# Will this change to a Trainium2 kernel pass its check?

The kernel runs 3 model parts in a row (beit, dsv2, gptneo) on the 8 cores of one Trainium2 chip. It is written with Tile and Bass and kept as a source tree under src/, which a build step joins into one file. The check builds it, runs it in the instruction-level simulator with the race detector on, and compares the outputs with a reference. The source before the change passes.

## The change

~~~diff
--- a/src/beit/finish.py
+++ b/src/beit/finish.py
@@ -15,5 +15,5 @@
     sb, (group, own) = env.sb, place(t)
     every = sb["dsv2.hT"][:, :, :, own] if group == 0 else sb["beit.y0_all"][:]
     to = env.outs[0][t * 128 : (t + 1) * 128, :]
-    return output.rows(env, every, sb[f"beit.y_flat{t % 2}"], sb[f"beit.y_rows{t % 2}"], to)
+    return output.rows(env, every, sb[f"beit.y_flat{t % 2}"], sb[f"beit.y_rows{t}"], to)
 
--- a/src/beit/plan.py
+++ b/src/beit/plan.py
@@ -29,12 +29,12 @@
     Buf("beit.w_down", (MT, D), BF, "start", "dsv2.hand"),
     *(Buf(f"beit.part{t}", (D,), BF, "beit.ffn", "dsv2.hand") for t in range(TT)),
     *(Buf(f"beit.yT{g}", (KT, (b - a) * SHARE), BF, "beit.ffn", "dsv2.experts") for g, (a, b) in enumerate(GROUPS)),
-    *(Buf(f"beit.y_flat{i}", (KT, 128), BF, "dsv2.experts", "neo.cache") for i in range(2)),
-    *(Buf(f"beit.y_rows{i}", (D,), BF, "dsv2.experts", "neo.cache") for i in range(2)),
+    *(Buf(f"beit.y_flat{i}", (KT, 128), BF, "dsv2.attention", "dsv2.norm") for i in range(2)),
+    *(Buf(f"beit.y_rows{t}", (D,), BF, "dsv2.attention", "dsv2.norm") for t in range(TT)),
     Buf("beit.mix_all", (TT, 128), BF, "beit.qkv", "dsv2.hand"),
     *(Buf(f"beit.h2T_all{t}", (8, KT, SHARE), BF, "beit.qkv", "dsv2.hand") for t in range(TT)),
     Buf("beit.parts", (TT, D), BF, "beit.qkv", "dsv2.hand"),
-    Buf("beit.y0_all", (8, KT, SHARE), BF, "dsv2.attention", "dsv2.experts"),
+    Buf("beit.y0_all", (8, KT, SHARE), BF, "dsv2.attention", "dsv2.norm"),
 ]
 LANDING_LATE = ("beit.y0_all",)
 LANDING = ("beit.mix_all", *(f"beit.h2T_all{t}" for t in range(TT)), "beit.parts")
--- a/src/common/output.py
+++ b/src/common/output.py
@@ -7,10 +7,12 @@
     nc.vector.tensor_copy(order[:, :, :half], every[:, :, :half])
     nc.scalar.copy(order[:, :, half:], every[:, :, half:])
     yield
-    for j in range(0, blocks, 8):
+    yield from turned(env, lambda j: flat[:, j, :], out, to)
+def turned(env, columns, out, to):
+    for j in range(0, out.shape[1] // 128, 8):
         ps = env.ps.take(TURN, (8, 128), BF)
         for i in range(8):
-            nc.tensor.transpose(ps[:, i, :], flat[:, j + i, :], env.k["eye"])
+            env.nc.tensor.transpose(ps[:, i, :], columns(j + i), env.k["eye"])
         env.evac.copy(out[:, j * 128 : (j + 8) * 128], ps[:].rearrange("p j f -> p (j f)"))
         yield
     env.store(to, out[:])
--- a/src/dsv2/finish.py
+++ b/src/dsv2/finish.py
@@ -4,11 +4,13 @@
 def run(env, a):
     nc, sb, y = env.nc, env.sb, env.sb[f"dsv2.yT{a}"]
     ps = reduce.columns(env, sb["dsv2.parts"][:, a], KT)
-    nc.vector.tensor_tensor(y[:], ps[:], sb["dsv2.x2T"][:, a], ALU.add)
-    env.ex.gather(sb[f"dsv2.y_all{a}"][:], y[:], "R p j t -> S p R j t")
+    nc.vector.tensor_tensor(y[:].rearrange("p t j -> p j t"), ps[:], sb["dsv2.x2T"][:, a], ALU.add)
+    env.ex.gather(everyone(env, a), y[:], "R p t j -> S p R t j")
     yield
+def everyone(env, a):
+    return env.sb[f"dsv2.h2T_all{a}"][:].rearrange("p r j t -> p r (j t)").rearrange("p r (t j) -> p r t j", j=KT)
 def rows(env, a):
-    sb = env.sb
     to = env.outs[1][a * 128 : (a + 1) * 128, :]
-    return output.rows(env, sb[f"dsv2.y_all{a}"][:], sb[f"dsv2.y_flat{a}"], sb[f"dsv2.y_rows{a % 2}"], to)
+    tokens = everyone(env, a).rearrange("p r t j -> p (r t) j")
+    return output.turned(env, lambda j: tokens[:, :, j], env.sb[f"dsv2.y_rows{a % 2}"], to)
 
--- a/src/dsv2/plan.py
+++ b/src/dsv2/plan.py
@@ -40,17 +40,15 @@
     *(Buf(f"dsv2.{n}{i}", (128,), BF, "dsv2.experts", "neo.attention") for n in ("silu", "lifted") for i in range(3)),
     *(Buf(f"dsv2.hid{a}", (MT, 128), BF, "dsv2.experts", "neo.last" if a == 1 else LAST[a]) for a in range(TT)),
     Buf("dsv2.w_down", (MT, D), BF, "dsv2.experts", "neo.attention"),
-    *(Buf(f"dsv2.yT{a}", (KT, SHARE), BF, "dsv2.experts", "end") for a in range(TT)),
-    *(Buf(f"dsv2.y_flat{a}", (KT, 128), BF, "neo.last", "end") for a in range(TT)),
+    *(Buf(f"dsv2.yT{a}", (SHARE, KT), BF, "dsv2.experts", "end") for a in range(TT)),
     *(Buf(f"dsv2.y_rows{i}", (D,), BF, "neo.last", "end") for i in range(2)),
-    Buf("dsv2.hT", (8, KH, OWN), BF, "beit.qkv", "dsv2.experts"),
+    Buf("dsv2.hT", (8, KH, OWN), BF, "beit.qkv", "dsv2.norm"),
     Buf("dsv2.latT", (8, BLOCKS, OWN), BF, "beit.qkv", "dsv2.attention"),
-    *(Buf(f"dsv2.y_all{a}", (8, KT, SHARE), BF, "dsv2.attention", "end") for a in range(TT)),
     Buf("dsv2.parts", (TT, D), BF, "dsv2.attention", "end"),
-    *(Buf(f"dsv2.h2T_all{a}", (8, KT, SHARE), BF, "dsv2.attention", LAST[a]) for a in range(TT)),
+    *(Buf(f"dsv2.h2T_all{a}", (8, KT, SHARE), BF, "dsv2.attention", "end") for a in range(TT)),
 ]
 HANDED = ("dsv2.hT", "dsv2.latT")
-LANDING = ("dsv2.parts", *(f"dsv2.y_all{a}" for a in range(TT)), *(f"dsv2.h2T_all{a}" for a in range(TT)))
+LANDING = ("dsv2.parts", *(f"dsv2.h2T_all{a}" for a in range(TT)))
 def loads(env):
     ins = env.ins
     whole = lambda tile: tile[:]
--- a/src/gptneo/norm.py
+++ b/src/gptneo/norm.py
@@ -1,7 +1,8 @@
 from src.common import norms
+from src.dsv2.finish import everyone
 from src.gptneo.config import B, EPS
 def rows_before(env):
-    return env.sb["dsv2.y_all2"][:, 7]
+    return everyone(env, 2)[:, 7].rearrange("p t j -> p j t")
 def run(env):
     env.vec.turn("neo")
     x = rows_before(env)
--- a/src/gptneo/plan.py
+++ b/src/gptneo/plan.py
@@ -7,9 +7,9 @@
     *vectors.bufs("neo", VECTORS, "neo.attention", "dsv2.attention"),
     Buf("neo.k_past", (B, HEADS, DH), BF, "dsv2.experts", "neo.attention"),
     Buf("neo.kT", (HEADS, B, PAST), BF, "neo.attention", "neo.attention"),
-    *(Buf(f"neo.w_{n}", (KT, HEADS * DH), BF, "neo.cache", "neo.attention") for n in "qkv"),
-    Buf("neo.v_past", (B, HEADS, DH), BF, "neo.last", "neo.attention"),
-    Buf("neo.w_o", (HEADS, D), BF, "neo.cache", "neo.attention"),
+    *(Buf(f"neo.w_{n}", (KT, HEADS * DH), BF, "dsv2.experts", "neo.attention") for n in "qkv"),
+    Buf("neo.v_past", (B, HEADS, DH), BF, "dsv2.experts", "neo.attention"),
+    Buf("neo.w_o", (HEADS, D), BF, "dsv2.experts", "neo.attention"),
     Buf("neo.b_o", (QUARTER,), BF, "dsv2.attention", "end"),
     Buf("neo.hT", (KT, B), BF, "neo.cache", "neo.attention"),
     Buf("neo.q", (PAIRS,), BF, "neo.attention", "neo.attention"),
@@ -34,9 +34,9 @@
     cache = lambda ap: ap.rearrange("b h r e -> r b h e")
     out = [load._replace(at="w4") for load in vectors.loads("neo", VECTORS, ins)]
     out += [Load("neo.k_past", whole, cache(ins["gptneo_k_past"][:, :, :, :]), at="w5")]
-    out += [Load(f"neo.w_{n}", whole, blocks(ins[f"gptneo_w_{n}"][:, :])) for n in "qkv"]
-    out.append(Load("neo.v_past", whole, cache(ins["gptneo_v_past"][:, :, :, :])))
-    out.append(Load("neo.w_o", whole, blocks(ins["gptneo_w_o"][:, :])))
+    out += [Load(f"neo.w_{n}", whole, blocks(ins[f"gptneo_w_{n}"][:, :]), at="w5") for n in "qkv"]
+    out.append(Load("neo.v_past", whole, cache(ins["gptneo_v_past"][:, :, :, :]), at="w5"))
+    out.append(Load("neo.w_o", whole, blocks(ins["gptneo_w_o"][:, :]), at="w5"))
     for c in range(4):
         quarter = ins["gptneo_b_o"][c * QUARTER : (c + 1) * QUARTER]
         out.append(Load("neo.b_o", lambda tile, c=c: tile[32 * c : 32 * c + B], quarter.partition_broadcast(B), at="w4"))
--- a/src/schedule.py
+++ b/src/schedule.py
@@ -70,63 +70,74 @@
     env.phase("dsv2.attention")
     landing = [env.sb[n] for n in (*beit_plan.LANDING_LATE, *dsv2_plan.LANDING, *neo_plan.LANDING)]
     with env.ex.open("dsv2", landing, 14):
-        norms_left = second_attention(env)
-        last_attention(env, *experts(env, norms_left))
+        last_attention(env, experts(env, second_attention(env)))
 def second_attention(env):
     stages = (dsv2_query.run, dsv2_lift.run, dsv2_attention.run, dsv2_project.run, dsv2_project.norm)
     Q, L, A, P, N = ([stage(env, a) for a in range(3)] for stage in stages)
+    first = [beit_finish.rows(env, t) for t in range(4)]
+    beit_finish.send_first(env)
+    steps(*first[1:])
     steps(*Q)
     steps(L[0], Q[0], A[0])
     env.stream.issue("w4", env.marks["dsv2.lift"])
-    steps(L[1], A[0], L[2], A[0], Q[2], P[0], A[2], Q[1], A[2], A[1], A[2])
+    steps(L[1], A[0], L[2], A[0], Q[2], P[0], A[2], Q[1], first[1], A[2], A[1], first[2], A[2])
     env.phase("dsv2.norm")
-    steps(N[0], A[1], N[0])
+    steps(first[0], N[0], A[1], N[0])
     env.tc.no_sync_barrier()
-    steps(P[2], A[1], P[1])
+    steps(P[2], first[3], A[1], first[0], P[1])
+    run_all(*first)
     return N
 def experts(env, N):
     stages = (dsv2_experts.up, dsv2_experts.down, dsv2_finish.run)
     U, D, F = ((lambda a, *columns, stage=stage: stage(env, a, *columns)) for stage in stages)
+    barrier = env.tc.no_sync_barrier
     env.phase("dsv2.experts")
     run_all(U(0, range(0, 2)))
     steps(N[2])
-    env.tc.no_sync_barrier()
+    barrier()
     run_all(U(0, range(2, 4)), N[2])
-    env.tc.no_sync_barrier()
+    barrier()
     env.stream.issue("w5", env.marks["dsv2.norm.last"])
-    run_all(U(0, range(4, 7)), N[1])
-    beit_finish.send_first(env)
-    first = [beit_finish.rows(env, t) for t in range(4)]
-    steps(first[1], first[2])
-    run_all(U(2), D(0))
+    run_all(U(0, range(4, 6)))
+    steps(N[1])
+    barrier()
+    run_all(U(0, range(6, 7)), N[1])
+    barrier()
+    run_all(U(2), D(2))
+    dsv2_experts.send(env, 2)
+    run_all(D(0))
     dsv2_experts.send(env, 0)
-    steps(first[1], first[2])
-    steps(first[1], first[2], first[3], first[0])
-    run_all(D(2))
-    dsv2_experts.send(env, 2)
-    run_all(first[3], first[0])
-    env.phase("neo.cache", env.marks["dsv2_up2"])
+    barrier()
+    env.phase("neo.cache")
+    run_all(F(2))
+    barrier()
+    run_all(U(1, range(0, 4)))
+    barrier()
+    norm = neo_norm.run(env)
     run_all(F(0))
-    env.tc.no_sync_barrier()
-    run_all(U(1), F(2))
-    norms.load_tables(env, env.marks["dsv2_up1"])
+    steps(norm, norm)
+    barrier()
+    run_all(U(1, range(4, 6)))
+    norms.load_tables(env, env.marks["dsv2_up1.last"])
+    steps(norm)
+    barrier()
+    run_all(U(1, range(6, 7)))
+    barrier()
+    norms.load_tables(env, env.marks["dsv2_up1.last"])
     env.phase("neo.last")
-    second = [dsv2_finish.rows(env, a) for a in range(3)]
-    steps(second[0])
-    run_all(D(1))
+    run_all(norm, D(1))
     dsv2_experts.send(env, 1)
-    return second, F(1)
-def last_attention(env, second, finish):
+    return F(1)
+def last_attention(env, finish):
+    rows = [dsv2_finish.rows(env, a) for a in range(3)]
     env.phase("neo.attention")
-    run_all(second[0])
-    weave(neo_norm.run(env), neo_cache.run(env))
+    run_all(neo_cache.run(env), neo_qkv.run(env))
     attention = neo_attention.run(env)
-    run_all(neo_qkv.run(env))
     steps(attention, attention)
     run_all(finish, attention, neo_project.run(env), neo_finish.base(env))
-    run_all(second[2])
+    run_all(rows[2], rows[0])
     env.tc.no_sync_barrier()
-    run_all(second[1], neo_finish.run(env))
+    run_all(rows[1], neo_finish.run(env))
 def run(env):
     with env.tc.manual_schedule(engines={ENG.PE, ENG.Pool}):
         first_half(env)
~~~

## Review

The change moves buffers, reorders the schedule and reuses dsv2.h2T_all as the landing tile of the second output. The first question is how src/schedule.py orders phases, streams, exchanges and barriers before the change.

~~~text
$ cat -n src/schedule.py | sed -n '1,80p'
1	from src.beit import attention as beit_attention
2	from src.beit import ffn as beit_ffn
3	from src.beit import finish as beit_finish
4	from src.beit import norm as beit_norm
5	from src.beit import plan as beit_plan
6	from src.beit import project as beit_project
7	from src.beit import qkv as beit_qkv
8	from src.beit.config import ORDER
9	from src.common import norms, warm
10	from src.common.order import pipeline, steps, weave
11	from src.common.order import run as run_all
12	from src.common.types import ENG
13	from src.dsv2 import attention as dsv2_attention
14	from src.dsv2 import experts as dsv2_experts
15	from src.dsv2 import finish as dsv2_finish
16	from src.dsv2 import fold as dsv2_fold
17	from src.dsv2 import hand as dsv2_hand
18	from src.dsv2 import lift as dsv2_lift
19	from src.dsv2 import plan as dsv2_plan
20	from src.dsv2 import project as dsv2_project
21	from src.dsv2 import query as dsv2_query
22	from src.gptneo import attention as neo_attention
23	from src.gptneo import cache as neo_cache
24	from src.gptneo import finish as neo_finish
25	from src.gptneo import norm as neo_norm
26	from src.gptneo import plan as neo_plan
27	from src.gptneo import project as neo_project
28	from src.gptneo import qkv as neo_qkv
29	PHASES = [
30	    "start", "beit.qkv", "beit.attention", "beit.ffn", "dsv2.hand", "dsv2.attention", "dsv2.norm",
31	    "dsv2.experts", "neo.cache", "neo.last", "neo.attention", "end",
32	]
33	def first_half(env):
34	    env.phase("start")
35	    norms.load_tables(env)
36	    warm.spin(env, 34)
37	    env.stream.issue("s1")
38	    env.load_own([*beit_plan.own_loads(env), *dsv2_plan.own_loads(env)])
39	    env.stream.issue("s2")
40	    env.stream.issue("small")
41	    env.phase("beit.qkv")
42	    with env.ex.open("beit", [env.sb[n] for n in (*beit_plan.LANDING, *dsv2_plan.HANDED)], 14):
43	        weave(beit_norm.run(env), beit_qkv.run(env))
44	        env.phase("beit.attention")
45	        env.stream.issue("s3")
46	        attention = [beit_attention.run(env, t) for t in ORDER]
47	        next(attention[0])
48	        beit_qkv.values(env)
49	        pipeline(attention)
50	        beit_norm.own(env)
51	        beit_project.fold_bias(env)
52	        warm.spin(env, 6)
53	        run_all(beit_project.run(env, 0), beit_project.run(env, 1))
54	        env.tc.no_sync_barrier()
55	        env.phase("beit.ffn")
56	        env.vec.turn("dsv2")
57	        dsv2_fold.tables(env)
58	        dsv2_fold.run(env)
59	        U = lambda t: beit_ffn.run(env, t)
60	        F = lambda t: beit_finish.run(env, t)
61	        warm.spin(env, 4)
62	        pipeline([U(1), U(2), U(3)])
63	        env.stream.issue("w2", env.marks["beit.up1"])
64	        env.phase("dsv2.hand")
65	        weave(F(1), U(0))
66	        norms.load_tables(env, env.marks["beit.up0.last"])
67	        run_all(F(2), F(3), dsv2_hand.run(env), F(0))
68	        warm.spin(env, 8)
69	def second_half(env):
70	    env.phase("dsv2.attention")
71	    landing = [env.sb[n] for n in (*beit_plan.LANDING_LATE, *dsv2_plan.LANDING, *neo_plan.LANDING)]
72	    with env.ex.open("dsv2", landing, 14):
73	        norms_left = second_attention(env)
74	        last_attention(env, *experts(env, norms_left))
75	def second_attention(env):
76	    stages = (dsv2_query.run, dsv2_lift.run, dsv2_attention.run, dsv2_project.run, dsv2_project.norm)
77	    Q, L, A, P, N = ([stage(env, a) for a in range(3)] for stage in stages)
78	    steps(*Q)
79	    steps(L[0], Q[0], A[0])
80	    env.stream.issue("w4", env.marks["dsv2.lift"])
~~~

The lines show the first half in order and two exchanges opened with count 14 each; the second half, which the change reorders, follows. The question now is where and how the rest of the second half runs, and the mark names it passes.

~~~text
$ cat -n src/schedule.py | sed -n '80,140p'
80	    env.stream.issue("w4", env.marks["dsv2.lift"])
81	    steps(L[1], A[0], L[2], A[0], Q[2], P[0], A[2], Q[1], A[2], A[1], A[2])
82	    env.phase("dsv2.norm")
83	    steps(N[0], A[1], N[0])
84	    env.tc.no_sync_barrier()
85	    steps(P[2], A[1], P[1])
86	    return N
87	def experts(env, N):
88	    stages = (dsv2_experts.up, dsv2_experts.down, dsv2_finish.run)
89	    U, D, F = ((lambda a, *columns, stage=stage: stage(env, a, *columns)) for stage in stages)
90	    env.phase("dsv2.experts")
91	    run_all(U(0, range(0, 2)))
92	    steps(N[2])
93	    env.tc.no_sync_barrier()
94	    run_all(U(0, range(2, 4)), N[2])
95	    env.tc.no_sync_barrier()
96	    env.stream.issue("w5", env.marks["dsv2.norm.last"])
97	    run_all(U(0, range(4, 7)), N[1])
98	    beit_finish.send_first(env)
99	    first = [beit_finish.rows(env, t) for t in range(4)]
100	    steps(first[1], first[2])
101	    run_all(U(2), D(0))
102	    dsv2_experts.send(env, 0)
103	    steps(first[1], first[2])
104	    steps(first[1], first[2], first[3], first[0])
105	    run_all(D(2))
106	    dsv2_experts.send(env, 2)
107	    run_all(first[3], first[0])
108	    env.phase("neo.cache", env.marks["dsv2_up2"])
109	    run_all(F(0))
110	    env.tc.no_sync_barrier()
111	    run_all(U(1), F(2))
112	    norms.load_tables(env, env.marks["dsv2_up1"])
113	    env.phase("neo.last")
114	    second = [dsv2_finish.rows(env, a) for a in range(3)]
115	    steps(second[0])
116	    run_all(D(1))
117	    dsv2_experts.send(env, 1)
118	    return second, F(1)
119	def last_attention(env, second, finish):
120	    env.phase("neo.attention")
121	    run_all(second[0])
122	    weave(neo_norm.run(env), neo_cache.run(env))
123	    attention = neo_attention.run(env)
124	    run_all(neo_qkv.run(env))
125	    steps(attention, attention)
126	    run_all(finish, attention, neo_project.run(env), neo_finish.base(env))
127	    run_all(second[2])
128	    env.tc.no_sync_barrier()
129	    run_all(second[1], neo_finish.run(env))
130	def run(env):
131	    with env.tc.manual_schedule(engines={ENG.PE, ENG.Pool}):
132	        first_half(env)
133	        second_half(env)
~~~

src/schedule.py imports steps, pipeline, weave and run from src/common/order.py. The question is what each does when a generator is exhausted or partly advanced.

~~~text
$ cat -n src/common/order.py | sed -n '1,40p'
1	from concourse import mybir
2	SYNC, LATER = (
3	    mybir.DependencyInfo(c, mybir.DependencyReason.DATA) for c in (mybir.DependencyClass.Sync, mybir.DependencyClass.NoSync)
4	)
5	def after(tc, late, early, info=SYNC):
6	    tc.add_manual_dep(late, getattr(early.ins, "name", None) or early.name, info)
7	def run(*threads):
8	    for thread in threads:
9	        for _ in thread:
10	            pass
11	def steps(*threads):
12	    for thread in threads:
13	        next(thread, None)
14	def pipeline(threads, lag=1):
15	    active, threads, step = [], list(threads), 0
16	    while active or threads:
17	        if threads and step % lag == 0:
18	            active.insert(0, threads.pop(0))
19	        active = [t for t in active if next(t, active) is not active]
20	        step += 1
21	def weave(*threads):
22	    active = list(threads)
23	    while active:
24	        active = [t for t in active if next(t, active) is not active]
25	def chain(*threads):
26	    for thread in threads:
27	        yield from thread
~~~

The question is where env, exchange and phase are defined.

~~~text
$ grep -rnE 'def (phase|open|gather|send|load_own|store|take)|marks|class Env|class Ex' src
src/schedule.py:63:        env.stream.issue("w2", env.marks["beit.up1"])
src/schedule.py:66:        norms.load_tables(env, env.marks["beit.up0.last"])
src/schedule.py:80:    env.stream.issue("w4", env.marks["dsv2.lift"])
src/schedule.py:96:    env.stream.issue("w5", env.marks["dsv2.norm.last"])
src/schedule.py:108:    env.phase("neo.cache", env.marks["dsv2_up2"])
src/schedule.py:112:    norms.load_tables(env, env.marks["dsv2_up1"])
src/common/banks.py:10:    def take(self, ring, shape, dtype=F32, rows=P):
src/common/pipes.py:8:    def take(self):
src/common/env.py:2:class Env:
src/common/env.py:6:        self.marks = {}
src/common/env.py:8:        self.marks.setdefault(name, inst)
src/common/env.py:9:        self.marks[f"{name}.last"] = inst
src/common/env.py:10:    def phase(self, name, gate=None):
src/common/env.py:13:    def store(self, to, src):
src/common/env.py:15:    def load_own(self, items):
src/common/exchange.py:2:class Exchange:
src/common/exchange.py:5:    def open(self, name, landing, count):
src/common/exchange.py:13:    def gather(self, dst, src, pattern, hold=False):
src/beit/finish.py:12:def send_first(env):
src/dsv2/experts.py:26:def send(env, a):
~~~

The grep placed open and gather in src/common/exchange.py. The question is how the exchange opens, gathers and counts its arrivals.

~~~text
$ cat -n src/common/exchange.py | sed -n '1,80p'
1	from src.common.types import ALL
2	class Exchange:
3	    def __init__(self, tc):
4	        self.tc, self.handle, self.next = tc, None, 0
5	    def open(self, name, landing, count):
6	        return Opened(self, name, [t[:] for t in landing], count)
7	    def _send(self, dst, src, hold=False, **pattern):
8	        sem = self.handle.sems[self.next]
9	        self.next += 1
10	        with self.tc.high_priority():
11	            inc = self.handle.remote_dma_broadcast_einops(dst, src, remote_sem=sem, **pattern)
12	        return self.handle.wait_inc(sem, inc, acquire=[dst], block_collective=hold)
13	    def gather(self, dst, src, pattern, hold=False):
14	        return self._send(dst, src, hold, repeat=pattern)
15	    def swap(self, dst, src, pattern):
16	        return self._send(dst, src, rearrange=pattern)
17	class Opened:
18	    def __init__(self, exchange, name, landing, count):
19	        self.exchange = exchange
20	        self.context = exchange.tc.collective(replica_groups=ALL, shared_outs=landing, sems=count, stream=name)
21	    def __enter__(self):
22	        self.exchange.handle, self.exchange.next = self.context.__enter__(), 0
23	    def __exit__(self, *error):
24	        self.exchange.handle = None
25	        return self.context.__exit__(*error)
~~~

The change reorders the calls of experts.up, down and send. The question is which tiles and marks they read and write.

~~~text
$ cat -n src/dsv2/experts.py | sed -n '1,60p'
1	from src.common import pipes
2	from src.common.banks import HIGH
3	from src.common.types import ACT
4	from src.dsv2.config import EXPERT, HID, KT, MT
5	SIZES = [min(128, HID - m * 128) for m in range(MT)]
6	def up(env, a, columns=range(MT)):
7	    sb, here, acts = env.sb, slice(a * 128, (a + 1) * 128), env.sb[f"dsv2.h2T_all{a}"]
8	    block = lambda w: lambda m: [(w[:, j, m * 128 : m * 128 + SIZES[m]], acts[:, :, j, :]) for j in range(KT)]
9	    def factors(m):
10	        if m * 128 >= EXPERT:
11	            return None
12	        return sb["dsv2.gate" if m * 128 + SIZES[m] <= EXPERT else "dsv2.gate_mixed"]
13	    weight = lambda m: factors(m) and factors(m)[:, here]
14	    scratch = [(sb[f"dsv2.silu{i}"], sb[f"dsv2.lifted{i}"]) for i in range(3)]
15	    weigh = {f.tensor.name: f for f in map(factors, columns) if f}.values()
16	    hid, gate, lift = sb[f"dsv2.hid{a}"], sb["dsv2.w_gate"], sb["dsv2.w_up"]
17	    sizes = {m: SIZES[m] for m in columns}
18	    pipes.gated(
19	        env, f"dsv2_up{a}", hid, sizes, block(gate), block(lift), ACT.Silu, weight, scratch, (acts, gate, lift), weigh
20	    )
21	    yield
22	def down(env, a):
23	    sb, part, hid, w = env.sb, env.sb[f"dsv2.part{a}"], env.sb[f"dsv2.hid{a}"], env.sb["dsv2.w_down"]
24	    pipes.rows(env, f"dsv2_down{a}", part, lambda cols: [(hid[:n, m, :], w[:n, m, cols]) for m, n in enumerate(SIZES)], (hid, w), ring=HIGH)
25	    yield
26	def send(env, a):
27	    sb, part = env.sb, env.sb[f"dsv2.part{a}"]
28	    env.ex.swap(sb["dsv2.parts"][:, a], part[:], "R (S t) n -> S (R t) n")
~~~

The change moves the first output's rows into dsv2.attention and dsv2.norm. The question is how src/beit/finish.py sends beit.y0_all.

~~~text
$ cat -n src/beit/finish.py | sed -n '1,30p'
1	from src.beit.config import KT, place
2	from src.common import output, reduce
3	from src.common.types import ALU, F32, SHARE
4	def run(env, t):
5	    nc, sb = env.nc, env.sb
6	    ps = reduce.columns(env, sb["beit.parts"][:, t], KT)
7	    y = env.small.tile([128, KT, SHARE], F32, name="y")
8	    env.mark(f"beit.finish{t}", nc.vector.tensor_tensor(y[:], ps[:], env.vec.spread("beit.ls_m", SHARE), ALU.mult))
9	    group, own = place(t)
10	    nc.vector.tensor_tensor(sb[f"beit.yT{group}"][:, :, own], y[:], sb["beit.base_m"][:, :, t * SHARE : (t + 1) * SHARE], ALU.add)
11	    yield
12	def send_first(env):
13	    env.ex.gather(env.sb["beit.y0_all"][:], env.sb["beit.yT1"][:], "R p j t -> S p R j t")
14	def rows(env, t):
15	    sb, (group, own) = env.sb, place(t)
16	    every = sb["dsv2.hT"][:, :, :, own] if group == 0 else sb["beit.y0_all"][:]
17	    to = env.outs[0][t * 128 : (t + 1) * 128, :]
18	    return output.rows(env, every, sb[f"beit.y_flat{t % 2}"], sb[f"beit.y_rows{t % 2}"], to)
~~~

src/beit/finish.py line 18 gives tiles t and t plus 2 the same beit.y_flat, and the change starts first[1], first[2] and first[3] together. The question is whether the first step of output.rows already writes that flat tile.

~~~text
$ cat -n src/common/output.py | sed -n '1,25p'
1	from src.common.banks import TURN
2	from src.common.types import BF
3	def rows(env, every, flat, out, to):
4	    nc, blocks = env.nc, flat.shape[1]
5	    order = flat[:].rearrange("p j (r t) -> p r j t", r=8)
6	    half = blocks // 2
7	    nc.vector.tensor_copy(order[:, :, :half], every[:, :, :half])
8	    nc.scalar.copy(order[:, :, half:], every[:, :, half:])
9	    yield
10	    for j in range(0, blocks, 8):
11	        ps = env.ps.take(TURN, (8, 128), BF)
12	        for i in range(8):
13	            nc.tensor.transpose(ps[:, i, :], flat[:, j + i, :], env.k["eye"])
14	        env.evac.copy(out[:, j * 128 : (j + 8) * 128], ps[:].rearrange("p j f -> p (j f)"))
15	        yield
16	    env.store(to, out[:])
~~~

src/beit/finish.py imports KT and place from src/beit/config.py. The question is what place, GROUPS and KT are, and the value of D.

~~~text
$ cat -n src/beit/config.py | sed -n '1,20p'
1	from src.common.types import SHARE, WAY8
2	T, D, FF = 512, 1024, 4096 // 8
3	HEADS, DH = 2, 64
4	KT, TT, MT = D // 128, T // 128, FF // 128
5	OWN = 64
6	EPS = 1e-6
7	SCALE = 0.125
8	SPAN = 1023 - 127
9	ORDER = (1, 2, 3, 0)
10	GROUPS = ((1, 4), (0, 1))
11	def place(t):
12	    g = next(g for g, (first, last) in enumerate(GROUPS) if first <= t < last)
13	    at = (t - GROUPS[g][0]) * SHARE
14	    return g, slice(at, at + SHARE)
15	SPEC = {
16	    "beit_w_q": (None, WAY8), "beit_w_k": (None, WAY8), "beit_w_v": (None, WAY8),
17	    "beit_b_q": (WAY8,), "beit_b_k": (WAY8,), "beit_pos_bias": (WAY8, None),
18	    "beit_w_up": (None, WAY8), "beit_b_up": (WAY8,), "beit_w_down": (WAY8, None),
19	}
20	VECTORS = [
~~~

beit/config.py gives KT of 8, so one step of rows transposes all eight blocks. The changed U calls pass ranges of columns into pipes.gated. The question is how src/common/pipes.py takes banks, semaphores and marks per call.

~~~text
$ cat -n src/common/pipes.py | sed -n '1,80p'
1	from src.common.banks import WIDE
2	from src.common.types import ALU
3	SETS = 3
4	class Pipes:
5	    def __init__(self, tc):
6	        self.sets = [[tc.alloc_semaphore(f"pipe{i}_{n}") for n in ("pe", "act", "dve")] for i in range(SETS)]
7	        self.turn = 0
8	    def take(self):
9	        self.turn += 1
10	        return self.sets[self.turn % SETS]
11	def products(nc, out, pairs):
12	    for i, (lhsT, rhs) in enumerate(pairs):
13	        last = nc.tensor.matmul(out, lhsT=lhsT, rhs=rhs, start=i == 0, stop=i == len(pairs) - 1)
14	    return last
15	def whole(tile):
16	    return tile[:] if tile.shape[0] == 128 else tile.tensor.ap()
17	def rows(env, name, part, pairs, reads, rows=128, ring=WIDE):
18	    nc, (pe, act, dve) = env.nc, env.pipes.take()
19	    chunks = [slice(c, c + 512) for c in range(0, part.shape[1], 512)]
20	    banks = [env.ps.take(ring, (512,), rows=rows) for _ in chunks]
21	    sides = ((nc.vector, nc.vector.tensor_copy, dve), (nc.scalar, nc.scalar.copy, act))
22	    n = len(chunks)
23	    done = {(sides[i % 2][2], i // 2 + 1): [whole(bank)] for i, bank in enumerate(banks)}
24	    done[pe, n] = [*map(whole, reads)]
25	    for i in (n - 1, n - 2):
26	        done[sides[i % 2][2], i // 2 + 1].append(whole(part))
27	    with env.tc.tile_critical(name=name, done=done):
28	        for i, (cols, bank) in enumerate(zip(chunks, banks)):
29	            products(nc, bank[:], pairs(cols)).then_inc(pe, 1)
30	            engine, copy, count = sides[i % 2]
31	            engine.wait_ge(pe, i + 1)
32	            copy(part[:, cols], bank[:]).then_inc(count, 1)
33	def gated(env, name, hid, sizes, gates, ups, act_func, weights, scratch, reads, weigh):
34	    nc, (pe, act, dve), count = env.nc, env.pipes.take(), len(sizes)
35	    banks = [[env.ps.take(WIDE, (128,)) for _ in range(2)] for _ in range(len(WIDE) // 2)]
36	    scratch = scratch[:count]
37	    done = {(pe, 2 * count): [*map(whole, reads)], (act, count): []}
38	    for used in (banks, scratch):
39	        for m in range(max(0, count - len(used)), count):
40	            done.setdefault((dve, 2 * (m + 1)), []).extend(map(whole, used[m % len(used)]))
41	    done[dve, 2 * count].extend(map(whole, (hid, *weigh)))
42	    with env.tc.tile_critical(name=name, done=done) as section:
43	        env.mark(name, section)
44	        for m, (block, n) in enumerate(sizes.items()):
45	            (gate, up), (silu, lifted) = banks[m % len(banks)], scratch[m % len(scratch)]
46	            if m >= len(banks):
47	                nc.tensor.wait_ge(dve, 2 * (m - len(banks) + 1))
48	            products(nc, gate[:n], gates(block)).then_inc(pe, 1)
49	            products(nc, up[:n], ups(block)).then_inc(pe, 1)
50	            nc.scalar.wait_ge(pe, 2 * m + 1)
51	            if m >= len(scratch):
52	                nc.scalar.wait_ge(dve, 2 * (m - len(scratch) + 1))
53	            nc.scalar.activation(silu[:n], gate[:n], act_func).then_inc(act, 1)
54	            nc.vector.wait_ge(pe, 2 * m + 2)
55	            weight = weights(block)
56	            if weight is None:
57	                nc.vector.tensor_copy(lifted[:n], up[:n]).then_inc(dve, 1)
58	            else:
59	                nc.vector.tensor_tensor(lifted[:n], up[:n], weight[:n], ALU.mult).then_inc(dve, 1)
60	            nc.vector.wait_ge(act, m + 1)
61	            nc.vector.wait_ge(dve, 2 * m + 1)
62	            nc.vector.tensor_tensor(hid[:n, block, :], lifted[:n], silu[:n], ALU.mult).then_inc(dve, 1)
~~~

src/beit/finish.py line 18 is the place that uses beit.y_flat. The two-step overwrite of beit.y_flat1 is decided by printed lines. The question is whether the check reports wrong values in output 0.

## Verdict

1. The change starts first[1], first[2] and first[3] together in dsv2.attention. It also reuses dsv2.h2T_all{a} for the gather of the second output in F(a), for each of the three a.
2. output.py lines 7 to 9: step one fills the flat tile; line 13 transposes it in step two. finish.py line 18 uses y_flat{t % 2}; the change widens only y_rows.
3. Before, schedule.py lines 100, 103 and 104 stepped first[1] three times before line 104 first stepped first[3].
4. Now first[3] overwrites beit.y_flat1 before first[1] transposes it. Rows 128 to 255 of output 0 then receive the tokens of tile 3. This weighs most and fires. first[0] comes after first[2] has transposed y_flat0.
5. h2T_all reuse: F(a) needs the parts of every core, each sent after D(a), which needs hid from U(a), the reader of h2T_all (experts.py lines 7, 24, 28). Closed.
6. Split U calls use per-call counts (pipes.py lines 34 to 41). The reset of those semaphores and the entry wait for y0_all were not read. Open, with low weight.

Forecast: wrong values.

## The check

~~~text
tile_stack_beit_dsv2_gptneo.py: 46 modules, 1418 lines
Relative error of output 0 in the simulator: 6.739e-01
Relative error of output 1 in the simulator: 5.898e-03
Relative error of output 2 in the simulator: 6.364e-03
E   AssertionError: relative error 6.739382e-01 > 2e-2 in output 0
E   assert 0.6739382101411326 < 0.02
1 failed
~~~

## Finding the cause

The output answers the question: output 0 fails at 6.739e-01 and outputs 1 and 2 pass, which matches an overwritten beit.y_flat1. The question is whether one flat tile for each token tile restores output 0 within the memory.

The message names output 0, relative error 6.739e-01 against a limit of 2e-2. src/beit/finish.py uses beit.y_flat{t % 2}, so tiles 1 and 3 share beit.y_flat1. In src/common/output.py lines 7 and 8 copy into the flat tile in the first step of rows, and the second step transposes it. The line of the change that sets it off is steps(*first[1:]) in second_attention: it runs the first step of first[1], first[2] and first[3] before any second step. The copy of tile 3 replaces that of tile 1, and first[1] then transposes the tokens of tile 3, so rows 128 to 255 are wrong. The change gave y_rows one buffer for each tile but left y_flat with two.

~~~diff
--- a/src/beit/finish.py
+++ b/src/beit/finish.py
@@ -15,5 +15,5 @@
     sb, (group, own) = env.sb, place(t)
     every = sb["dsv2.hT"][:, :, :, own] if group == 0 else sb["beit.y0_all"][:]
     to = env.outs[0][t * 128 : (t + 1) * 128, :]
-    return output.rows(env, every, sb[f"beit.y_flat{t % 2}"], sb[f"beit.y_rows{t}"], to)
+    return output.rows(env, every, sb[f"beit.y_flat{t}"], sb[f"beit.y_rows{t}"], to)
 
--- a/src/beit/plan.py
+++ b/src/beit/plan.py
@@ -29,7 +29,7 @@
     Buf("beit.w_down", (MT, D), BF, "start", "dsv2.hand"),
     *(Buf(f"beit.part{t}", (D,), BF, "beit.ffn", "dsv2.hand") for t in range(TT)),
     *(Buf(f"beit.yT{g}", (KT, (b - a) * SHARE), BF, "beit.ffn", "dsv2.experts") for g, (a, b) in enumerate(GROUPS)),
-    *(Buf(f"beit.y_flat{i}", (KT, 128), BF, "dsv2.attention", "dsv2.norm") for i in range(2)),
+    *(Buf(f"beit.y_flat{t}", (KT, 128), BF, "dsv2.attention", "dsv2.norm") for t in range(TT)),
     *(Buf(f"beit.y_rows{t}", (D,), BF, "dsv2.attention", "dsv2.norm") for t in range(TT)),
     Buf("beit.mix_all", (TT, 128), BF, "beit.qkv", "dsv2.hand"),
     *(Buf(f"beit.h2T_all{t}", (8, KT, SHARE), BF, "beit.qkv", "dsv2.hand") for t in range(TT)),
~~~

The kernel likely passes: each of the four tiles has its own flat buffer, so no copy can replace tokens before their transposes. The two added buffers take 4096 bytes per partition in dsv2.attention and dsv2.norm, which likely fit. Outputs 1 and 2 likely stay near 6e-03.

~~~text
tile_stack_beit_dsv2_gptneo.py: 46 modules, 1418 lines
Relative error of output 0 in the simulator: 3.436e-03
Relative error of output 1 in the simulator: 5.898e-03
Relative error of output 2 in the simulator: 6.364e-03
1 passed
~~~

The fix was run again with one part left out at a time (lines of the changed kernel):
- src/beit/finish.py:18: needed; without it: E   AssertionError: relative error 6.739382e-01 > 2e-2 in output 0
- src/beit/plan.py:32: needed; without it: E   KeyError: 'beit.y_flat2'

## Why

In src/beit/finish.py line 18, rows of tiles 1 and 3 share beit.y_flat1. In src/common/output.py the first step of rows copies tokens into that flat tile, and the second step transposes them. The changed second_attention calls steps(*first[1:]), so the copy for tile 3 comes before the transposes for tile 1, which then take the tokens of tile 3. The changed kernel failed with relative error 6.739e-01 in output 0; with one flat tile for each token tile it passed at 3.436e-03, and putting back the line in finish.py alone brought 6.739382e-01 again. Output 0 failed where the copy for tile 3 into a shared beit.y_flat1 came before the transposes for tile 1, and held where those transposes came first, as before the change, or each tile had its own flat buffer.

Read before the verdict: src/schedule.py:1-80, src/schedule.py:80-140, src/common/order.py:1-40, src/common/exchange.py:1-80, src/dsv2/experts.py:1-60, src/beit/finish.py:1-30, src/common/output.py:1-25, src/beit/config.py:1-20, src/common/pipes.py:1-80.
